# Will this change to a Trainium2 kernel pass its check?

The kernel runs 3 model parts in a row (whispe, codegen350, persimmon) on the 8 cores of one Trainium2 chip. It is written with Tile and Bass and kept as a source tree under src/, which a build step joins into one file. The check builds it, runs it in the instruction-level simulator with the race detector on, and compares the outputs with a reference. The source before the change passes.

## The change

~~~diff
--- a/src/common/consts.py
+++ b/src/common/consts.py
@@ -52,11 +52,13 @@
         rest = (np.arange(P) % HEAD >= ROT).astype(np.float32)[:, None]
         table = nc.inline_tensor(np.concatenate([PARTS[n]() for n in REST] + [rest], axis=1), name="const_table")
         raw, self.tile, self.rest = kit.sb("consts.raw"), kit.sb("consts"), kit.sb("rest")
-        kit.stream.fetch(raw, [(raw[:], table[:, :])], nc.scalar)
-        nc.gpsimd.tensor_copy(self.tile[:], raw[:, :WIDE])
-        nc.gpsimd.tensor_copy(self.rest[:], raw[:, WIDE:])
+        kit.stream.fetch(raw, [(raw[:], table[:, :])], nc.sync)
+        self.raw = raw
         at = 0
         for name, n in REST.items():
             setattr(self, name, self.tile[:, at : at + n])
             at += n
+    def cast_rest(self, kit):
+        kit.nc.gpsimd.tensor_copy(self.tile[:], self.raw[:, :WIDE])
+        kit.nc.gpsimd.tensor_copy(self.rest[:], self.raw[:, WIDE:])
 
--- a/src/common/exchange.py
+++ b/src/common/exchange.py
@@ -1,4 +1,5 @@
 from src.common.dims import GROUPS
+from src.common.order import wait_for
 class Channel:
     def __init__(self, kit, outs, sems, stream=None):
         self.kit = kit
@@ -9,12 +10,14 @@
         return self
     def __exit__(self, *args):
         return self.guard.__exit__(*args)
-    def _send(self, dst, src, **how):
+    def _send(self, dst, src, gate=None, **how):
         sem = self.free.pop(0)
         inc = self.cc.remote_dma_broadcast_einops(dst, src, remote_sem=sem, **how)
+        if gate is not None:
+            wait_for(self.kit, self.cc.last_trigger, gate, "the DMA engines are another exchange's")
         return self.cc.wait_inc(sem, inc, acquire=[dst])
-    def gather(self, dst, src, pattern):
-        return self._send(dst, src, repeat=pattern)
+    def gather(self, dst, src, pattern, gate=None):
+        return self._send(dst, src, gate, repeat=pattern)
     def swap(self, dst, src, pattern):
         return self._send(dst, src, rearrange=pattern)
 def gather(kit, dst, src, pattern, stream=None):
--- a/src/common/norms.py
+++ b/src/common/norms.py
@@ -8,8 +8,21 @@
     nc.vector.bn_aggr(mv[lo:hi, 0:2], raw[lo:hi])
     nc.vector.tensor_scalar(col(2), col(1), EPS, None, ALU.add)
     nc.vector.tensor_scalar(col(3), col(0), -1.0, None, ALU.mult)
-    nc.gpsimd.tensor_tensor(col(4), col(2), kit.consts.power[lo:hi, :], ALU.pow)
-    nc.gpsimd.tensor_tensor(col(5), col(3), col(4), ALU.mult)
+    return root(kit, mv, lo, hi)
+def stats_act(kit, name, x, junk, lo, hi):
+    nc = kit.nc
+    mv, n = kit.sb(name + ".mv"), x.shape[1]
+    col = lambda i: mv[lo:hi, i : i + 1]
+    nc.scalar.activation(junk, x, ACTF.Identity, accum_out=col(0))
+    nc.gpsimd.tensor_scalar(col(3), col(0), -1.0 / n, None, ALU.mult)
+    nc.scalar.activation(junk, x, ACTF.Square, bias=col(3), accum_out=col(1))
+    nc.gpsimd.tensor_scalar(col(2), col(1), 1.0 / n, EPS, ALU.mult, ALU.add)
+    nc.gpsimd.tensor_scalar(col(0), col(3), -1.0, None, ALU.mult)
+    return root(kit, mv, lo, hi)
+def root(kit, mv, lo, hi):
+    col = lambda i: mv[lo:hi, i : i + 1]
+    kit.nc.gpsimd.tensor_tensor(col(4), col(2), kit.consts.power[lo:hi, :], ALU.pow)
+    kit.nc.gpsimd.tensor_tensor(col(5), col(3), col(4), ALU.mult)
     return col(0), col(4), col(5)
 def halves(x):
     return [x[:, c : c + COLS] for c in range(0, x.shape[1], COLS)]
--- a/src/common/vecs.py
+++ b/src/common/vecs.py
@@ -1,27 +1,26 @@
 from src.common.arena import Buf
 from src.common.dims import BF16, F32, P
-def bufs(first, last):
-    return [Buf("rows", (P, P), BF16, first, first), Buf("cols", (P, P), F32, first, last), Buf("cols16", (P, P), BF16, first, last)]
+def bufs(group, first, last):
+    return [Buf(f"{group}.rows", (P, P), BF16, first, first), Buf(f"{group}.cols", (P, P), F32, first, last), Buf(f"{group}.cols16", (P, P), BF16, first, last)]
 class Vecs:
-    def __init__(self, kit, names):
-        self.kit, self.at, n = kit, {}, 0
+    def __init__(self, kit, group, names):
+        self.kit, self.group, self.at, self.n = kit, group, {}, 0
         for name in names:
             count = kit.ins[name].shape[0] // P
-            self.at[name] = (n, count)
-            n += count
-        assert n <= P
-        self.n = n
-    def load(self):
-        self.rows = self.kit.sb("rows")
+            self.at[name] = (self.n, count)
+            self.n += count
+        assert self.n <= P
+    def load(self, queue):
+        self.rows = self.kit.sb(f"{self.group}.rows")
         pairs = []
         for name, (at, count) in self.at.items():
             pairs.append((self.rows[at : at + count, :], self.kit.ins[name].rearrange("(r c) -> r c", c=P)))
-        self.kit.stream.fetch(self.rows, pairs, self.kit.nc.scalar)
-    def turn(self, eye, bank):
+        self.kit.stream.fetch(self.rows, pairs, queue)
+    def turn(self, bank):
         nc, n = self.kit.nc, self.n
         ps = self.kit.ps("vecs.turn", [bank], (P, P), dtype=BF16)
-        nc.tensor.transpose(ps[:, :n], self.rows[:n, :], eye[:n, :n])
-        self.cols, self.cols16 = self.kit.sb("cols"), self.kit.sb("cols16")
+        nc.tensor.transpose(ps[:, :n], self.rows[:n, :], self.kit.consts.eye[:n, :n])
+        self.cols, self.cols16 = self.kit.sb(f"{self.group}.cols"), self.kit.sb(f"{self.group}.cols16")
         nc.vector.tensor_copy(self.cols[:, :n], ps[:, :n])
         nc.vector.tensor_copy(self.cols16[:, :n], ps[:, :n])
     def col(self, name, k=0):
@@ -34,4 +33,13 @@
     def col16(self, name, k=0):
         at, _ = self.at[name]
         return self.cols16[:, at + k : at + k + 1]
+class Groups:
+    def __init__(self, groups):
+        self.home = {name: g for g in groups for name in g.at}
+    def col(self, name, k=0):
+        return self.home[name].col(name, k)
+    def span(self, name):
+        return self.home[name].span(name)
+    def col16(self, name, k=0):
+        return self.home[name].col16(name, k)
 
--- a/src/persimmon/enter.py
+++ b/src/persimmon/enter.py
@@ -4,11 +4,6 @@
 from src.common.norms import center, center_act, stats
 from src.persimmon.config import IN
 FLIP = (6, 7)
-def load(kit):
-    live = kit.live
-    live.y1 = kit.sb("y1")
-    kit.nc.gpsimd.memset(live.y1[0:OWN, WIDTH:IN], 0.0)
-    kit.nc.sync.dma_start(out=live.y1[2 * OWN : 2 * OWN + 1, :], in_=kit.ins["persimmon_b_down"].rearrange("(o c) -> o c", o=1))
 def run(kit):
     nc, live = kit.nc, kit.live
     lo, hi = OWN, 2 * OWN
--- a/src/schedule.py
+++ b/src/schedule.py
@@ -1,4 +1,5 @@
 from contextlib import ExitStack
+from concourse import mybir
 from src.codegen350 import angles, plan as plan2
 from src.codegen350 import attend as attend2, config as config2, down as down2, enter as enter2, finish as finish2, qkv as qkv2, up as up2
 from src.common import consts, softmax, stream, vecs
@@ -7,12 +8,13 @@
 from src.common.exchange import Channel
 from src.common.kit import Kit
 from src.persimmon import config as config3, down as down3, enter as enter3, finish as finish3, merge, plan as plan3, up as up3
-from src.whispe import attend, config, ffn, finish, norm_a, out_proj, plan, qkv
+from src.whispe import attend, begin, config, ffn, finish, out_proj, plan
 STAGES = plan.STAGES + plan2.STAGES + plan3.STAGES
 FIRST, LAST = STAGES[0], STAGES[-1]
 SHARED = [
     *consts.bufs(FIRST, LAST),
-    *vecs.bufs(FIRST, LAST),
+    *vecs.bufs("vecs1", FIRST, plan.FFN),
+    *vecs.bufs("vecs2", FIRST, LAST),
     Buf("y0", (config.ROWS + 1, WIDTH), BF16, FIRST, plan2.FINISH),
     Buf("y0all", (config.ROWS, CORES, WIDTH), BF16, plan2.ENTER, plan2.DOWN),
     Buf("y1", (config2.ROWS + 1, config3.IN), BF16, FIRST, LAST),
@@ -28,33 +30,23 @@
         second(kit)
         third(kit)
 def first(kit):
-    ins = kit.ins
-    kit.consts = consts.Consts(kit)
-    norm_a.load(kit)
-    kit.vecs = vecs.Vecs(kit, config.COLUMNS + config2.COLUMNS + config3.COLUMNS)
-    kit.vecs.load()
-    kit.stream.pump(1)
-    kit.consts.load_rest(kit)
-    kit.live.b_v = kit.sb("whispe.b_v")
-    kit.nc.scalar.dma_start(out=kit.live.b_v[:], in_=ins["whispe_b_v"][:].partition_broadcast(128))
-    softmax.prepare(kit, "whispe", kit.nc.gpsimd.memset)
-    kit.stream.pump(4)
-    kit.vecs.turn(kit.consts.eye, 0)
-    for part in range(2):
-        norm_a.run(kit, part)
-        qkv.run(kit, part)
-    out_proj.load(kit)
-    finish.load(kit)
-    enter3.load(kit)
-    kit.stream.pump(5)
+    tc, engines = kit.tc, mybir.EngineType
+    groups = [vecs.Vecs(kit, "vecs1", config.COLUMNS), vecs.Vecs(kit, "vecs2", config2.COLUMNS + config3.COLUMNS)]
+    kit.vecs = vecs.Groups(groups)
+    with tc.manual_schedule(engines={engines.SP, engines.PE, engines.Activation, engines.DVE, engines.Pool}):
+        kit.consts = consts.Consts(kit)
+        begin.loads(kit, *groups)
+        begin.run(kit, groups[0])
+        kit.consts.cast_rest(kit)
+        groups[1].turn(0)
     attend.run(kit)
+    angles.load(kit)
     out_proj.residual(kit)
     out_proj.run(kit)
     kit.stream.pump(9, gate=kit.live.gate1)
-    angles.load(kit)
     out_proj.keep(kit)
+    angles.run(kit, (2, 3))
     ffn.run(kit)
-    angles.run(kit, (2, 3))
     kit.stream.pump(3)
 def second(kit):
     live = kit.live
@@ -62,9 +54,9 @@
     live.mix, live.hid, live.got = kit.sb("codegen350.mix"), kit.sb("codegen350.hid"), {}
     enter2.run(kit)
     finish.run(kit)
-    finish.store(kit)
     qkv2.turned(kit, qkv2.K, (0, 1))
     kit.stream.pump(8, gate=live.gate2)
+    finish.store(kit, live.gate2)
     qkv2.turned(kit, qkv2.Q, (1,))
     qkv2.values(kit)
     attend2.scores(kit, 1)
--- /dev/null
+++ b/src/whispe/begin.py
@@ -0,0 +1,35 @@
+from src.common import softmax
+from src.whispe import norm_a, out_proj, qkv
+from src.whispe.config import BLOCKS, TILES
+def loads(kit, first, rest):
+    nc = kit.nc
+    norm_a.load(kit)
+    first.load(nc.sync)
+    kit.stream.pump(1)
+    b_v = kit.live.b_v = kit.sb("whispe.b_v")
+    kit.stream.fetch(b_v, [(b_v[:], kit.ins["whispe_b_v"][:].partition_broadcast(128))], nc.sync)
+    kit.consts.load_rest(kit)
+    rest.load(nc.sync)
+    kit.stream.pump(2)
+    out_proj.load(kit)
+    kit.stream.pump(7)
+def run(kit, first):
+    nc = kit.nc
+    softmax.prepare(kit, "whispe", nc.vector.memset)
+    cols, banks = {}, {}
+    for t in range(TILES + 1):
+        if t < TILES:
+            cols[t] = norm_a.sums(kit, t)
+        if t == 1:
+            first.turn(0)
+        if t > 0:
+            j = (t - 1) // norm_a.PER
+            if (t - 1) % norm_a.PER == 0:
+                banks[j] = norm_a.banks_of(kit, j)
+            norm_a.flip(kit, t - 1, cols[t - 1], banks[j])
+        if t > 1 and t % norm_a.PER == 0:
+            norm_a.put(kit, j, banks[j])
+        if t > 2 and t % norm_a.PER == 1:
+            qkv.run(kit, j - 1)
+    qkv.run(kit, BLOCKS - 1)
+
--- a/src/whispe/config.py
+++ b/src/whispe/config.py
@@ -4,7 +4,6 @@
 BLOCKS = TOKENS // BLOCK
 ROWS = BLOCKS * OWN
 TILES = TOKENS // P
-PART = 3 * P
 HIDDEN = 4096
 CHUNK = 512
 CHUNKS = HIDDEN // CHUNK
--- a/src/whispe/finish.py
+++ b/src/whispe/finish.py
@@ -1,16 +1,14 @@
 from src.common.dims import BLOCK, COLS, CORES, OWN
-from src.common.exchange import gather
+from src.common.exchange import Channel
 from src.whispe.config import BLOCKS, ROWS
-def load(kit):
-    kit.live.y0 = kit.sb("y0")
-    kit.nc.sync.dma_start(out=kit.live.y0[ROWS : ROWS + 1, :], in_=kit.ins["codegen350_b_down"].rearrange("(o c) -> o c", o=1))
 def run(kit):
     nc, live = kit.nc, kit.live
     nc.scalar.copy(live.y0[:ROWS, :COLS], live.down[0][:])
     nc.vector.tensor_copy(live.y0[:ROWS, COLS:], live.down[1][:])
-def store(kit):
+def store(kit, gate):
     every = kit.sb("y0all")
-    gather(kit, every[:], kit.live.y0[:ROWS, :], "R p c -> S p R c", stream="out")
+    with Channel(kit, [every[:]], 1, stream="out") as channel:
+        channel.gather(every[:], kit.live.y0[:ROWS, :], "R p c -> S p R c", gate)
     out = kit.outs[0]
     for j in range(BLOCKS):
         rows = out[j * BLOCK : (j + 1) * BLOCK, :].rearrange("(r i) c -> i r c", r=CORES)
--- a/src/whispe/norm_a.py
+++ b/src/whispe/norm_a.py
@@ -1,29 +1,33 @@
-from src.common.dims import ACTF, ALU, BF16, KT, P
-from src.common.norms import center, halves, stats
-from src.whispe.config import PART, TILES
-PER = PART // P
+from src.common.dims import ACTF, ALU, BF16, BLOCK, KT, P
+from src.common.norms import center, center_act, halves, stats, stats_act
+from src.whispe.config import TILES
+PER = BLOCK // P
+BANKS = ((4, 5), (6, 7))
+ON_ACT = (1, 3)
 def load(kit):
     x, nc = kit.ins["whispe_x"], kit.nc
-    kit.live.x = []
-    for t in range(TILES):
-        tile = kit.sb("whispe.x")
+    kit.live.x = [kit.sb("whispe.x") for _ in range(TILES)]
+    for t, tile in enumerate(kit.live.x):
         kit.stream.fetch(tile, [(tile[:], x[t * P : (t + 1) * P, :])], nc.scalar if t % 2 else nc.sync)
-        kit.live.x.append(tile)
     kit.live.h = kit.sb("whispe.h")
-def run(kit, part):
+def sums(kit, t):
+    x = kit.live.x[t]
+    if t in ON_ACT:
+        return stats_act(kit, "whispe.ln", x[:], kit.sb("whispe.n")[:], 0, P)
+    return stats(kit, "whispe.ln", halves(x[:]), 0, P)
+def flip(kit, t, cols, banks):
+    nc, n = kit.nc, kit.sb("whispe.n")
+    (center_act if t in ON_ACT else center)(kit, n[:], kit.live.x[t][:], cols)
+    for k in range(KT):
+        nc.tensor.transpose(banks[k // 4][:, k % 4, t % PER * P : (t % PER + 1) * P], n[:, k * P : (k + 1) * P], kit.consts.eye)
+def banks_of(kit, j):
+    return [kit.ps("whispe.turn", [b], (P, 4, BLOCK), dtype=BF16) for b in BANKS[j % 2]]
+def put(kit, j, banks):
     nc, live = kit.nc, kit.live
-    pair = [kit.ps("whispe.turn", [4 + b], (P, 2, PART), dtype=BF16) for b in range(KT // 2)]
-    for i in range(PER):
-        t = part * PER + i
-        cols = stats(kit, "whispe.ln", halves(live.x[t][:]), 0, P)
-        n = kit.sb("whispe.n")
-        center(kit, n[:], live.x[t][:], cols)
-        for k in range(KT):
-            nc.tensor.transpose(pair[k // 2][:, k % 2, i * P : (i + 1) * P], n[:, k * P : (k + 1) * P], kit.consts.eye)
     for k in range(KT):
-        out, src = live.h[:, k, part * PART : (part + 1) * PART], pair[k // 2][:, k % 2, :]
+        out, src = live.h[:, k, j * BLOCK : (j + 1) * BLOCK], banks[k // 4][:, k % 4, :]
         g, b = kit.vecs.col("whispe_g_a", k), kit.vecs.col("whispe_b_a", k)
-        if k // 2 == 3:
+        if k // 4:
             nc.vector.tensor_scalar(out, src, g, b, ALU.mult, ALU.add)
         else:
             nc.scalar.activation(out, src, ACTF.Identity, bias=b, scale=g)
--- a/src/whispe/out_proj.py
+++ b/src/whispe/out_proj.py
@@ -7,11 +7,15 @@
 def load(kit):
     nc, live = kit.nc, kit.live
     live.xo, live.hi, live.lo = kit.sb("whispe.xo"), kit.sb("whispe.hi"), kit.sb("whispe.lo")
+    live.y0, live.y1 = kit.sb("y0"), kit.sb("y1")
     pid = nc.sync.partition_id()
-    for j in range(BLOCKS):
-        nc.sync.dma_start(out=live.xo[j * OWN : (j + 1) * OWN, :], in_=kit.ins["whispe_x"][bass.ds(pid * OWN + j * BLOCK, OWN), :])
-    for tile, name in ((live.xo, "whispe_b_o"), (live.hi, "whispe_b_down")):
-        nc.sync.dma_start(out=tile[ROWS : ROWS + 1, :], in_=kit.ins[name].rearrange("(o c) -> o c", o=1))
+    row = lambda name: kit.ins[name].rearrange("(o c) -> o c", o=1)
+    pairs = [(live.xo[j * OWN : (j + 1) * OWN, :], kit.ins["whispe_x"][bass.ds(pid * OWN + j * BLOCK, OWN), :]) for j in range(BLOCKS)]
+    kit.stream.fetch(live.xo, pairs + [(live.xo[ROWS : ROWS + 1, :], row("whispe_b_o"))], nc.sync)
+    kit.stream.fetch(live.hi, [(live.hi[ROWS : ROWS + 1, :], row("whispe_b_down"))], nc.sync)
+    kit.stream.fetch(live.y0, [(live.y0[ROWS : ROWS + 1, :], row("codegen350_b_down"))], nc.sync)
+    kit.stream.fetch(live.y1, [(live.y1[2 * OWN : 2 * OWN + 1, :], row("persimmon_b_down"))], nc.sync)
+    nc.vector.memset(live.y1[0:OWN, WIDTH:], 0.0)
 def residual(kit):
     nc, live = kit.nc, kit.live
     live.out = [kit.ps("whispe.o", [b], (ROWS, COLS)) for b in OUT]
--- a/src/whispe/plan.py
+++ b/src/whispe/plan.py
@@ -6,7 +6,7 @@
 NORM, QKV, ATTEND, OUT, FFN, FINISH = STAGES
 BUFS = [
     Buf("whispe.x", (P, WIDTH), BF16, NORM, NORM, TILES),
-    Buf("whispe.n", (P, WIDTH), BF16, NORM, NORM, 3),
+    Buf("whispe.n", (P, WIDTH), BF16, NORM, NORM, 4),
     Buf("whispe.ln.raw", (P, 2, 6), F32, NORM, NORM, TILES),
     Buf("whispe.ln.mv", (P, 6), F32, NORM, NORM, TILES),
     Buf("whispe.h", (P, KT, TOKENS), BF16, NORM, QKV),
--- a/src/whispe/qkv.py
+++ b/src/whispe/qkv.py
@@ -1,24 +1,20 @@
-from src.common.dims import ACTF, ALU, HEAD, KT, P
+from src.common.dims import ACTF, ALU, BLOCK, HEAD, KT, P
 from src.common.softmax import ROWS
-from src.whispe.config import PART, TOKENS
 BANKS = (0, 1, 2, 3)
-def run(kit, part):
+def run(kit, j):
     nc, live = kit.nc, kit.live
     w = kit.stream.get("whispe.qkv")
     weight = lambda i, k: w[:, (i * KT + k) * P : (i * KT + k + 1) * P]
-    span = slice(part * PART, (part + 1) * PART)
+    span = slice(j * BLOCK, (j + 1) * BLOCK)
     for i, (dst, bias) in enumerate(((live.q, "whispe_b_q"), (live.k, "whispe_b_k"))):
-        ps = kit.ps("whispe.proj", BANKS, (P, PART))
+        ps = kit.ps("whispe.proj", BANKS, (P, BLOCK))
         for k in range(KT):
             nc.tensor.matmul(ps[:], lhsT=weight(i, k), rhs=live.h[:, k, span], start=k == 0, stop=k == KT - 1)
         col = kit.vecs.col(bias)
-        for h, (lo, hi) in enumerate(ROWS):
-            if i == 0:
-                nc.scalar.activation(dst[h][lo:hi, span], ps[lo:hi, :], ACTF.Identity, bias=col[lo:hi, :])
-            else:
-                nc.vector.tensor_scalar(dst[h][lo:hi, span], ps[lo:hi, :], col[lo:hi, :], None, ALU.add)
-    for i in range(PART // P):
-        t = part * (PART // P) + i
+        (alo, ahi), (blo, bhi) = ROWS
+        nc.scalar.activation(dst[0][alo:ahi, span], ps[alo:ahi, :], ACTF.Identity, bias=col[alo:ahi, :])
+        nc.vector.tensor_scalar(dst[1][blo:bhi, span], ps[blo:bhi, :], col[blo:bhi, :], None, ALU.add)
+    for t in range(BLOCK // P * j, BLOCK // P * (j + 1)):
         ps = kit.ps("whispe.proj", BANKS, (P, 2, HEAD))
         for k in range(KT):
             nc.tensor.matmul(ps[:], lhsT=live.h[:, k, t * P : (t + 1) * P], rhs=weight(2, k), start=k == 0, stop=k == KT - 1)
~~~

## Review

The diff sends new fetches through kit.stream.fetch and moves the early pumps of src/schedule.py into src/whispe/begin.py with the counts 1, 2 and 7. This look asks how src/common/stream.py waits, counts semaphores, places tiles and orders pumped loads.

~~~text
$ cat -n src/common/stream.py | sed -n '1,80p'
1	from dataclasses import dataclass
2	from src.common.arena import Buf
3	from src.common.dims import BF16, P
4	from src.common.order import wait_for
5	SLOT = 4096
6	SLOTS = 16
7	SEMS = 12
8	TICKS = 16
9	@dataclass
10	class Load:
11	    name: str
12	    last: str
13	    views: list
14	def bufs(loads, first):
15	    return [Buf(f"ring{s}", (P, SLOT), BF16, first, loads[s::SLOTS][-1].last) for s in range(SLOTS)]
16	class Stream:
17	    def __init__(self, kit, loads):
18	        self.kit, self.slots, self.loads, self.next, self.ring = kit, {}, loads, 0, 0
19	        self.sems = [kit.tc.alloc_semaphore(f"stream{i}") for i in range(SEMS)]
20	    def fetch(self, tile, pairs, queue, gate=None):
21	        sem = self.sems[self.ring % SEMS]
22	        self.ring += 1
23	        with self.kit.tc.tile_critical(name="fetch", done={(sem, TICKS * len(pairs)): [tile[:]]}) as section:
24	            for out, view in pairs:
25	                queue.dma_start(out=out, in_=view).then_inc(sem, TICKS)
26	        if gate is not None:
27	            wait_for(self.kit, section, gate, "the exchange has the DMA engines")
28	    def pump(self, count, gate=None):
29	        for load in self.loads[self.next : self.next + count]:
30	            slot, at, pairs = self.kit.arena.take(f"ring{self.next % SLOTS}"), 0, []
31	            for view in load.views:
32	                n = 1
33	                for x in view.shape[1:]:
34	                    n *= x
35	                dst = slot[:, at : at + n]
36	                if len(view.shape) == 3:
37	                    dst = dst.rearrange("p (a b) -> p a b", a=view.shape[1])
38	                pairs.append((dst, view))
39	                at += n
40	            assert at <= SLOT, load.name
41	            self.fetch(slot, pairs, self.kit.nc.sync, gate)
42	            gate = None
43	            self.slots[load.name] = slot
44	            self.next += 1
45	    def get(self, name):
46	        return self.slots[name]
~~~

stream.py lines 19 to 25 show 12 semaphores reused in turn by each fetch, and line 30 takes ring slots from the arena. The diff rewrites first() in src/schedule.py. This look asks for the shared buffers, the order of calls and the pump counts in that file.

~~~text
$ cat -n src/schedule.py | sed -n '1,80p'
1	from contextlib import ExitStack
2	from src.codegen350 import angles, plan as plan2
3	from src.codegen350 import attend as attend2, config as config2, down as down2, enter as enter2, finish as finish2, qkv as qkv2, up as up2
4	from src.common import consts, softmax, stream, vecs
5	from src.common.arena import Buf
6	from src.common.dims import BF16, COLS, CORES, WIDTH
7	from src.common.exchange import Channel
8	from src.common.kit import Kit
9	from src.persimmon import config as config3, down as down3, enter as enter3, finish as finish3, merge, plan as plan3, up as up3
10	from src.whispe import attend, config, ffn, finish, norm_a, out_proj, plan, qkv
11	STAGES = plan.STAGES + plan2.STAGES + plan3.STAGES
12	FIRST, LAST = STAGES[0], STAGES[-1]
13	SHARED = [
14	    *consts.bufs(FIRST, LAST),
15	    *vecs.bufs(FIRST, LAST),
16	    Buf("y0", (config.ROWS + 1, WIDTH), BF16, FIRST, plan2.FINISH),
17	    Buf("y0all", (config.ROWS, CORES, WIDTH), BF16, plan2.ENTER, plan2.DOWN),
18	    Buf("y1", (config2.ROWS + 1, config3.IN), BF16, FIRST, LAST),
19	    Buf("y1all", (config2.ROWS, CORES, WIDTH), BF16, plan3.ENTER, LAST),
20	]
21	def run(tc, ins, outs):
22	    with ExitStack() as stack:
23	        loads = config.loads(ins) + config2.loads(ins) + config3.loads(ins)
24	        bufs = SHARED + stream.bufs(loads, FIRST) + plan.BUFS + plan2.BUFS + plan3.BUFS
25	        kit = Kit(tc, ins, outs, bufs, STAGES, loads)
26	        kit.arena.open(stack)
27	        first(kit)
28	        second(kit)
29	        third(kit)
30	def first(kit):
31	    ins = kit.ins
32	    kit.consts = consts.Consts(kit)
33	    norm_a.load(kit)
34	    kit.vecs = vecs.Vecs(kit, config.COLUMNS + config2.COLUMNS + config3.COLUMNS)
35	    kit.vecs.load()
36	    kit.stream.pump(1)
37	    kit.consts.load_rest(kit)
38	    kit.live.b_v = kit.sb("whispe.b_v")
39	    kit.nc.scalar.dma_start(out=kit.live.b_v[:], in_=ins["whispe_b_v"][:].partition_broadcast(128))
40	    softmax.prepare(kit, "whispe", kit.nc.gpsimd.memset)
41	    kit.stream.pump(4)
42	    kit.vecs.turn(kit.consts.eye, 0)
43	    for part in range(2):
44	        norm_a.run(kit, part)
45	        qkv.run(kit, part)
46	    out_proj.load(kit)
47	    finish.load(kit)
48	    enter3.load(kit)
49	    kit.stream.pump(5)
50	    attend.run(kit)
51	    out_proj.residual(kit)
52	    out_proj.run(kit)
53	    kit.stream.pump(9, gate=kit.live.gate1)
54	    angles.load(kit)
55	    out_proj.keep(kit)
56	    ffn.run(kit)
57	    angles.run(kit, (2, 3))
58	    kit.stream.pump(3)
59	def second(kit):
60	    live = kit.live
61	    softmax.prepare(kit, "codegen350", kit.nc.gpsimd.memset)
62	    live.mix, live.hid, live.got = kit.sb("codegen350.mix"), kit.sb("codegen350.hid"), {}
63	    enter2.run(kit)
64	    finish.run(kit)
65	    finish.store(kit)
66	    qkv2.turned(kit, qkv2.K, (0, 1))
67	    kit.stream.pump(8, gate=live.gate2)
68	    qkv2.turned(kit, qkv2.Q, (1,))
69	    qkv2.values(kit)
70	    attend2.scores(kit, 1)
71	    qkv2.turned(kit, qkv2.Q, (0,))
72	    attend2.weigh(kit, 1)
73	    attend2.scores(kit, 0)
74	    attend2.weigh(kit, 0)
75	    up2.run(kit, 1)
76	    down2.run(kit, 1)
77	    merge.run(kit)
78	    up2.run(kit, 0)
79	    finish2.run(kit, 1)
80	    enter3.run(kit)
~~~

The ring slots and every kit.sb tile come from the arena that stream.py lines 2 and 30 name, and the diff changes Buf entries for rows, cols, whispe.n, vecs1 and vecs2. This look asks how src/common/arena.py places buffers by their first and last stage, and what take checks.

~~~text
$ cat -n src/common/arena.py | sed -n '1,70p'
1	from dataclasses import dataclass
2	from math import prod
3	from src.common.dims import BANK, BF16, F32
4	LIMIT = 204 * 1024
5	@dataclass(frozen=True)
6	class Buf:
7	    name: str
8	    shape: tuple
9	    dtype: object
10	    first: str
11	    last: str
12	    count: int = 1
13	    @property
14	    def bytes(self):
15	        size = prod(self.shape[1:]) * (2 if self.dtype is BF16 else 4)
16	        return -(-size // 32) * 32
17	def plan(bufs, stages):
18	    at = {s: i for i, s in enumerate(stages)}
19	    slots = [(b, i) for b in bufs for i in range(b.count)]
20	    slots.sort(key=lambda x: (-(at[x[0].last] - at[x[0].first] + 1) * x[0].bytes, x[0].name, x[1]))
21	    placed, out = [], {}
22	    for b, i in slots:
23	        lo, hi = at[b.first], at[b.last]
24	        assert lo <= hi, b
25	        taken = sorted((o, o + n) for o, n, l, h in placed if l <= hi and lo <= h)
26	        off = 0
27	        for s, e in taken:
28	            if off + b.bytes <= s:
29	                break
30	            off = max(off, e)
31	        placed.append((off, b.bytes, lo, hi))
32	        out[b.name, i] = off
33	    top = max(o + n for o, n, _, _ in placed)
34	    assert top <= LIMIT, f"the plan needs {top} bytes per partition"
35	    return out
36	class Arena:
37	    def __init__(self, tc, bufs, stages):
38	        self.bufs = {b.name: b for b in bufs}
39	        assert len(self.bufs) == len(bufs)
40	        self.offsets = plan(bufs, stages)
41	        self.turn = {}
42	        self.tc = tc
43	    def open(self, stack):
44	        self.sbuf = stack.enter_context(self.tc.sbuf_pool(name="arena", bufs=1))
45	        self.psum = stack.enter_context(self.tc.psum_pool(name="banks", bufs=1))
46	        return self
47	    def take(self, name):
48	        b = self.bufs[name]
49	        n = self.turn[name] = self.turn.get(name, -1) + 1
50	        return self.sbuf.tile(list(b.shape), b.dtype, name=f"{name}_{n}".replace(".", "_"), offset=self.offsets[name, n % b.count])
51	    def bank(self, name, index, shape, dtype=F32):
52	        n = self.turn[name] = self.turn.get(name, -1) + 1
53	        return self.psum.tile(list(shape), dtype, name=f"{name}_{n}".replace(".", "_"), offset=index * BANK)
54	    def turn_of(self, name, banks, shape, dtype=F32):
55	        n = self.turn.get(name, -1) + 1
56	        return self.bank(name, banks[n % len(banks)], shape, dtype)
~~~

arena.py lines 17 to 33 share bytes between buffers whose stage ranges do not meet, so a tile taken earlier than its first stage may land on a live one. The diff moves angles.load before out_proj.residual and angles.run before ffn.run. This look asks what src/codegen350/angles.py takes, reads and writes.

~~~text
$ cat -n src/codegen350/angles.py | sed -n '1,50p'
1	from src.codegen350.config import TILES, TOKENS
2	from src.common.consts import ROT
3	from src.common.dims import ACTF, BF16, P
4	N = ROT // 2
5	def load(kit):
6	    kit.live.angles = kit.sb("codegen350.angles")
7	    for i, name in enumerate(("cos", "sin")):
8	        kit.nc.sync.dma_start(out=kit.live.angles[:, i], in_=kit.ins["codegen350_" + name].rearrange("(a p) i -> p a i", p=P))
9	def run(kit, banks):
10	    nc, live = kit.nc, kit.live
11	    flat = kit.sb("codegen350.turned")
12	    for i, name in enumerate(("cos", "sin")):
13	        ps = kit.ps("codegen350.turn", banks[:1], (N, TOKENS), dtype=BF16)
14	        for a in range(TILES):
15	            nc.tensor.transpose(ps[:, a * P : (a + 1) * P], live.angles[:, i, a, :], kit.consts.eye)
16	        nc.vector.tensor_copy(flat[:, i, :], ps[:])
17	        wide = kit.ps("codegen350.spread", banks[1:], (P, TOKENS))
18	        nc.tensor.matmul(wide[:], lhsT=kit.consts.spread[:N, :], rhs=flat[:, i, :], start=True, stop=True)
19	        out = kit.sb("codegen350." + name)
20	        bias = kit.consts.rest[:] if name == "cos" else 0.0
21	        nc.scalar.activation(out[:], wide[:], ACTF.Identity, bias=bias)
22	        setattr(live, name, out)
~~~

arena.py lines 18 to 25 decide sharing by the first and last stages of a Buf, and schedule.py lines 54 and 57 hold the old angles calls. This look asks for each Buf entry and each STAGES line in src/, to see which tiles may share bytes.

~~~text
$ grep -rnE 'Buf\(|STAGES =|= STAGES' src
src/schedule.py:11:STAGES = plan.STAGES + plan2.STAGES + plan3.STAGES
src/schedule.py:12:FIRST, LAST = STAGES[0], STAGES[-1]
src/schedule.py:16:    Buf("y0", (config.ROWS + 1, WIDTH), BF16, FIRST, plan2.FINISH),
src/schedule.py:17:    Buf("y0all", (config.ROWS, CORES, WIDTH), BF16, plan2.ENTER, plan2.DOWN),
src/schedule.py:18:    Buf("y1", (config2.ROWS + 1, config3.IN), BF16, FIRST, LAST),
src/schedule.py:19:    Buf("y1all", (config2.ROWS, CORES, WIDTH), BF16, plan3.ENTER, LAST),
src/common/vecs.py:4:    return [Buf("rows", (P, P), BF16, first, first), Buf("cols", (P, P), F32, first, last), Buf("cols16", (P, P), BF16, first, last)]
src/common/stream.py:15:    return [Buf(f"ring{s}", (P, SLOT), BF16, first, loads[s::SLOTS][-1].last) for s in range(SLOTS)]
src/common/consts.py:37:    out = [Buf("eye.raw", (P, P), F32, first, first), Buf("consts.raw", (P, WIDE + 1), F32, first, first)]
src/common/consts.py:38:    out += [Buf("eye", (P, P), BF16, first, last), Buf("consts", (P, WIDE), BF16, first, last)]
src/common/consts.py:39:    return out + [Buf("rest", (P, 1), F32, first, last), Buf("ones", (P, P), BF16, first, last), Buf("power", (P, 1), F32, first, last)]
src/whispe/plan.py:5:STAGES = ["whispe.norm", "whispe.qkv", "whispe.attend", "whispe.out", "whispe.ffn", "whispe.finish"]
src/whispe/plan.py:6:NORM, QKV, ATTEND, OUT, FFN, FINISH = STAGES
src/whispe/plan.py:8:    Buf("whispe.x", (P, WIDTH), BF16, NORM, NORM, TILES),
src/whispe/plan.py:9:    Buf("whispe.n", (P, WIDTH), BF16, NORM, NORM, 3),
src/whispe/plan.py:10:    Buf("whispe.ln.raw", (P, 2, 6), F32, NORM, NORM, TILES),
src/whispe/plan.py:11:    Buf("whispe.ln.mv", (P, 6), F32, NORM, NORM, TILES),
src/whispe/plan.py:12:    Buf("whispe.h", (P, KT, TOKENS), BF16, NORM, QKV),
src/whispe/plan.py:13:    Buf("whispe.b_v", (P, P), BF16, NORM, QKV),
src/whispe/plan.py:14:    *[Buf(f"whispe.{x}{h}", (P, TOKENS), BF16, NORM, ATTEND) for x in "qk" for h in range(2)],
src/whispe/plan.py:15:    Buf("whispe.v", (P, TILES, 2, PITCH), BF16, NORM, ATTEND),
src/whispe/plan.py:16:    Buf("whispe.neg", (P, 2), BF16, ATTEND, ATTEND, 6),
src/whispe/plan.py:17:    Buf("whispe.p", (P, 2, BLOCK), BF16, ATTEND, ATTEND, 12),
src/whispe/plan.py:18:    Buf("whispe.rec", (P, 2, 1), F32, ATTEND, ATTEND, 4),
src/whispe/plan.py:19:    Buf("whispe.rows", (P, 2, P), BF16, ATTEND, ATTEND, 2),
src/whispe/plan.py:20:    Buf("whispe.mix", (P, CORES, ROWS), BF16, ATTEND, OUT),
src/whispe/plan.py:21:    Buf("whispe.mixed", (P, CORES, ROWS), BF16, ATTEND, OUT),
src/whispe/plan.py:22:    Buf("whispe.xo", (ROWS + 1, WIDTH), BF16, NORM, OUT),
src/whispe/plan.py:23:    Buf("whispe.hi", (ROWS + 1, WIDTH), BF16, NORM, FFN),
src/whispe/plan.py:24:    Buf("whispe.lo", (ROWS, WIDTH), BF16, NORM, FFN),
src/whispe/plan.py:25:    Buf("whispe.lnm.raw", (ROWS, 2, 6), F32, OUT, OUT),
src/whispe/plan.py:26:    Buf("whispe.lnm.mv", (ROWS, 6), F32, OUT, OUT),
src/whispe/plan.py:27:    Buf("whispe.n2", (ROWS, WIDTH), BF16, OUT, OUT),
src/whispe/plan.py:28:    Buf("whispe.h2", (P, KT, ROWS), BF16, OUT, FFN),
src/whispe/plan.py:29:    Buf("whispe.hid", (P, 4, ROWS), BF16, FFN, FFN, 3),
src/persimmon/plan.py:4:STAGES = ["persimmon.enter", "persimmon.up", "persimmon.down", "persimmon.finish"]
src/persimmon/plan.py:5:ENTER, UP, DOWN, FINISH = STAGES
src/persimmon/plan.py:7:    Buf("persimmon.half", (P, HIDDEN), F32, "codegen350.down", UP, 2),
src/persimmon/plan.py:8:    Buf("persimmon.w", (P, KT, HIDDEN), BF16, "codegen350.down", UP),
src/persimmon/plan.py:9:    Buf("persimmon.bias", (P, HT), F32, "codegen350.down", UP),
(75 lines in all)
~~~

angles.py lines 6 to 19 show that load takes codegen350.angles and run takes turned, cos and sin; the grep listed whispe and shared stages but cut off before src/codegen350/plan.py. This look asks from which stage those four tiles are placed, since both calls now come earlier.

~~~text
$ cat -n src/codegen350/plan.py | sed -n '1,45p'
1	from src.codegen350.config import BLOCKS, HT, ROWS, TILES, TOKENS
2	from src.common.arena import Buf
3	from src.common.consts import ROT
4	from src.common.dims import BF16, BLOCK, CORES, F32, KT, P, WIDTH
5	from src.common.heads import PITCH
6	STAGES = ["codegen350.enter", "codegen350.qkv", "codegen350.attend", "codegen350.up", "codegen350.down", "codegen350.finish"]
7	ENTER, QKV, ATTEND, UP, DOWN, FINISH = STAGES
8	BUFS = [
9	    Buf("codegen350.ln.raw", (ROWS, 2, 6), F32, ENTER, ENTER),
10	    Buf("codegen350.ln.mv", (ROWS, 6), F32, ENTER, ENTER),
11	    Buf("codegen350.n", (ROWS, WIDTH), BF16, ENTER, ENTER),
12	    Buf("codegen350.own", (P, KT, ROWS), BF16, ENTER, QKV),
13	    Buf("codegen350.h", (P, CORES, KT, ROWS), BF16, ENTER, DOWN),
14	    Buf("codegen350.angles", (P, 2, TILES, ROT // 2), BF16, ENTER, ENTER),
15	    Buf("codegen350.turned", (ROT // 2, 2, TOKENS), BF16, ENTER, ENTER),
16	    Buf("codegen350.cos", (P, TOKENS), BF16, ENTER, DOWN),
17	    Buf("codegen350.sin", (P, TOKENS), BF16, ENTER, DOWN),
18	    Buf("codegen350.byc", (P, TOKENS), BF16, QKV, DOWN, 2),
19	    Buf("codegen350.bys", (P, TOKENS), BF16, QKV, DOWN, 2),
20	    Buf("codegen350.flat", (P, TOKENS), BF16, QKV, QKV),
21	    *[Buf(f"codegen350.{x}{h}", (P, TOKENS), BF16, ENTER, DOWN) for x in "qk" for h in range(2)],
22	    Buf("codegen350.v", (P, TILES, 2, PITCH), BF16, ENTER, DOWN),
23	    Buf("codegen350.neg", (P, 2), BF16, ATTEND, DOWN, 4),
24	    Buf("codegen350.p", (P, 2, BLOCK), BF16, ATTEND, DOWN, 6),
25	    Buf("codegen350.rec", (P, 2, 1), F32, ATTEND, DOWN, 4),
26	    Buf("codegen350.rows", (P, 2, P), BF16, ATTEND, DOWN, 2),
27	    Buf("codegen350.mix", (P, BLOCKS, BLOCK), BF16, ATTEND, DOWN),
28	    Buf("codegen350.hid", (P, HT, BLOCKS, BLOCK), BF16, UP, DOWN),
29	    Buf("codegen350.part", (P, 2, WIDTH), BF16, DOWN, FINISH, 2),
30	    Buf("codegen350.got", (P, 2, WIDTH), BF16, DOWN, FINISH, 2),
31	]
~~~

schedule.py lines 50 to 58 place the angles calls next to attend, out_proj and ffn, and the diff adds tile fetches in src/whispe/out_proj.py. This look asks for the tiles and banks that residual, run and keep take there, where gate1 comes from, and whether they meet banks 2 and 3.

~~~text
$ cat -n src/whispe/out_proj.py | sed -n '1,60p'
1	import concourse.bass as bass
2	from src.common.dims import ALU, BLOCK, COLS, KT, OWN, WIDTH
3	from src.common.flip import flip_rows, gain_bias
4	from src.common.norms import center, center_act, stats
5	from src.whispe.config import BLOCKS, ROWS
6	OUT, FLIP = (0, 1), (2, 3)
7	def load(kit):
8	    nc, live = kit.nc, kit.live
9	    live.xo, live.hi, live.lo = kit.sb("whispe.xo"), kit.sb("whispe.hi"), kit.sb("whispe.lo")
10	    pid = nc.sync.partition_id()
11	    for j in range(BLOCKS):
12	        nc.sync.dma_start(out=live.xo[j * OWN : (j + 1) * OWN, :], in_=kit.ins["whispe_x"][bass.ds(pid * OWN + j * BLOCK, OWN), :])
13	    for tile, name in ((live.xo, "whispe_b_o"), (live.hi, "whispe_b_down")):
14	        nc.sync.dma_start(out=tile[ROWS : ROWS + 1, :], in_=kit.ins[name].rearrange("(o c) -> o c", o=1))
15	def residual(kit):
16	    nc, live = kit.nc, kit.live
17	    live.out = [kit.ps("whispe.o", [b], (ROWS, COLS)) for b in OUT]
18	    for n, ps in enumerate(live.out):
19	        rhs = live.xo[: ROWS + 1, n * COLS : (n + 1) * COLS]
20	        nc.tensor.matmul(ps[:], lhsT=kit.consts.pick3[: ROWS + 1, :], rhs=rhs, start=True, stop=False, skip_group_check=True)
21	def run(kit):
22	    nc, live = kit.nc, kit.live
23	    for n, ps in enumerate(live.out):
24	        for k in range(KT):
25	            w = kit.stream.get(f"whispe.o{k // (KT // 2)}").rearrange("p (k c) -> p k c", c=WIDTH)
26	            rhs = w[:, k % (KT // 2), n * COLS : (n + 1) * COLS]
27	            mm = nc.tensor.matmul(ps[:], lhsT=live.mixed[:, k, :], rhs=rhs, start=False, stop=k == KT - 1, skip_group_check=True)
28	            live.gate1 = mm if n == k == 0 else live.gate1
29	    cols = stats(kit, "whispe.lnm", [ps[:] for ps in live.out], 0, ROWS)
30	    n2 = kit.sb("whispe.n2")
31	    center(kit, n2[:, :COLS], live.out[0][:], cols)
32	    center_act(kit, n2[:, COLS:], live.out[1][:], cols)
33	    flipped = flip_rows(kit, "whispe.flip", FLIP, n2, 0, ROWS, kit.consts.eye)
34	    live.h2 = kit.sb("whispe.h2")
35	    gain_bias(kit, live.h2, flipped, "whispe_g_m", "whispe_b_m")
36	def keep(kit):
37	    nc, live = kit.nc, kit.live
38	    for n, ps in enumerate(live.out):
39	        cols = slice(n * COLS, (n + 1) * COLS)
40	        nc.scalar.copy(live.hi[:ROWS, cols], ps[:])
41	        nc.vector.tensor_tensor(live.lo[:, cols], ps[:], live.hi[:ROWS, cols], ALU.subtract)
~~~

codegen350/plan.py lines 14 to 17 place angles, turned, cos and sin from stage codegen350.enter, so they may lie on whispe.xo, hi, lo, h2, hid or ring slots; after the diff run precedes ffn.run. Closing this needs real offsets. This look asks for the numeric sizes used by those Buf entries.

~~~text
$ grep -rnE '^(P|KT|WIDTH|OWN|BLOCK|COLS|CORES|PITCH|HIDDEN|HT|ROWS|TILES|TOKENS|ROT|HEAD|IN|WIDE|BLOCKS|BANK|REST|CHUNKS|P, [A-Z, ]+|[A-Z]+, [A-Z, ]+) = ' src
src/schedule.py:12:FIRST, LAST = STAGES[0], STAGES[-1]
src/common/dims.py:2:P = 128
src/common/dims.py:3:CORES = 8
src/common/dims.py:5:BLOCK = 256
src/common/dims.py:6:OWN = BLOCK // CORES
src/common/dims.py:8:WIDTH = 1024
src/common/dims.py:9:KT = WIDTH // P
src/common/dims.py:10:HEAD = 64
src/common/dims.py:11:COLS = 512
src/common/dims.py:12:BANK = 2048
src/common/consts.py:5:ROT = 32
src/common/consts.py:34:REST = {n: w for n, w in WIDTHS.items() if n != "eye"}
src/common/consts.py:35:WIDE = sum(REST.values())
src/common/softmax.py:3:ROWS = ((0, HEAD), (HEAD, P))
src/common/heads.py:4:PITCH = HEAD + 2
src/whispe/config.py:3:TOKENS = 768
src/whispe/config.py:4:BLOCKS = TOKENS // BLOCK
src/whispe/config.py:5:ROWS = BLOCKS * OWN
src/whispe/config.py:6:TILES = TOKENS // P
src/whispe/config.py:8:HIDDEN = 4096
src/whispe/config.py:10:CHUNKS = HIDDEN // CHUNK
src/whispe/plan.py:6:NORM, QKV, ATTEND, OUT, FFN, FINISH = STAGES
src/whispe/ffn.py:3:UP, DOWN = (4, 5), (6, 7)
src/whispe/out_proj.py:6:OUT, FLIP = (0, 1), (2, 3)
src/persimmon/config.py:3:IN = 2048
src/persimmon/config.py:4:HIDDEN = 1024
src/persimmon/config.py:5:HT = HIDDEN // P
src/persimmon/plan.py:5:ENTER, UP, DOWN, FINISH = STAGES
src/persimmon/finish.py:3:BANK = 0
src/codegen350/config.py:3:TOKENS = 512
src/codegen350/config.py:4:BLOCKS = TOKENS // BLOCK
src/codegen350/config.py:5:ROWS = BLOCKS * OWN
src/codegen350/config.py:6:TILES = TOKENS // P
src/codegen350/config.py:7:HIDDEN = 512
src/codegen350/config.py:8:HT = HIDDEN // P
src/codegen350/plan.py:7:ENTER, QKV, ATTEND, UP, DOWN, FINISH = STAGES
src/codegen350/qkv.py:4:PROJ, TURN = (2, 3), (4, 5)
src/codegen350/qkv.py:5:Q, K, V = range(3)
~~~

arena.py line 20 orders buffers by stage count times bytes, so entries that begin at codegen350.down also compete with cos and sin; the grep over Buf entries cut off after src/persimmon/plan.py line 9. This look asks for the sizes and stages of the other persimmon tiles.

~~~text
$ cat -n src/persimmon/plan.py | sed -n '1,40p'
1	from src.common.arena import Buf
2	from src.common.dims import BF16, BLOCK, COLS, CORES, F32, KT, OWN, P, WIDTH
3	from src.persimmon.config import HIDDEN, HT, IN
4	STAGES = ["persimmon.enter", "persimmon.up", "persimmon.down", "persimmon.finish"]
5	ENTER, UP, DOWN, FINISH = STAGES
6	BUFS = [
7	    Buf("persimmon.half", (P, HIDDEN), F32, "codegen350.down", UP, 2),
8	    Buf("persimmon.w", (P, KT, HIDDEN), BF16, "codegen350.down", UP),
9	    Buf("persimmon.bias", (P, HT), F32, "codegen350.down", UP),
10	    Buf("persimmon.ln.raw", (2 * OWN, 2, 6), F32, ENTER, ENTER),
11	    Buf("persimmon.ln.mv", (2 * OWN, 6), F32, ENTER, ENTER),
12	    Buf("persimmon.n", (2 * OWN, WIDTH), BF16, ENTER, ENTER),
13	    Buf("persimmon.own", (P, KT, OWN), BF16, ENTER, UP),
14	    Buf("persimmon.h", (P, CORES, KT, OWN), BF16, ENTER, UP),
15	    Buf("persimmon.r", (P, BLOCK), F32, UP, UP, 3),
16	    Buf("persimmon.hid", (P, HT, BLOCK), BF16, UP, DOWN),
17	    Buf("persimmon.part", (P, 2, COLS), BF16, DOWN, FINISH, 4),
18	    Buf("persimmon.got", (P, 2, COLS), BF16, DOWN, FINISH, 4),
19	    Buf("y2", (P, COLS), BF16, DOWN, FINISH),
20	    Buf("y2all", (P, CORES, COLS), BF16, DOWN, FINISH),
21	]
~~~

stream.py line 15 ends each ring slot at the last stage of its last load, and line 30 uses slot next modulo 16; the number and stages of loads decide where cos and sin may lie. This look asks how the three config files build that list of loads.

~~~text
$ grep -rnE 'Load\(|loads\(|loads \+?=|return loads|return \[|for .* in range\((HALVES|CHUNKS|UPS|DOWNS|N|[A-Z]+ // [A-Z0-9]+|[248])\)\]' src
src/schedule.py:23:        loads = config.loads(ins) + config2.loads(ins) + config3.loads(ins)
src/common/vecs.py:4:    return [Buf("rows", (P, P), BF16, first, first), Buf("cols", (P, P), F32, first, last), Buf("cols16", (P, P), BF16, first, last)]
src/common/stream.py:15:    return [Buf(f"ring{s}", (P, SLOT), BF16, first, loads[s::SLOTS][-1].last) for s in range(SLOTS)]
src/common/softmax.py:17:    live.q = [kit.sb(f"{name}.q{h}") for h in range(2)]
src/common/softmax.py:18:    live.k = [kit.sb(f"{name}.k{h}") for h in range(2)]
src/common/heads.py:71:    tiles = [keys_pass(kit, a, j, h) for h in range(2)]
src/common/norms.py:15:    return [x[:, c : c + COLS] for c in range(0, x.shape[1], COLS)]
src/whispe/config.py:14:def loads(ins):
src/whispe/config.py:16:    out = [Load("whispe.qkv", "whispe.qkv", [k_tiles("w_q"), k_tiles("w_k"), k_tiles("w_v")])]
src/whispe/config.py:18:    out += [Load(f"whispe.o{h}", "whispe.out", [w_o[:, h * KT // 2 : (h + 1) * KT // 2, :]]) for h in range(2)]
src/whispe/config.py:22:        out.append(Load(f"whispe.up{c}", "whispe.ffn", [up[:, :, c * CHUNK : (c + 1) * CHUNK]]))
src/whispe/config.py:23:        out.append(Load(f"whispe.down{c}", "whispe.ffn", [down[:, c * per : (c + 1) * per, :]]))
src/whispe/norm_a.py:15:    pair = [kit.ps("whispe.turn", [4 + b], (P, 2, PART), dtype=BF16) for b in range(KT // 2)]
src/whispe/plan.py:14:    *[Buf(f"whispe.{x}{h}", (P, TOKENS), BF16, NORM, ATTEND) for x in "qk" for h in range(2)],
src/persimmon/config.py:9:def loads(ins):
src/persimmon/config.py:13:    out = [Load(f"persimmon.up{u}", "persimmon.enter", [up[:, h + PAIR * u : h + PAIR * (u + 1), :] for h in (0, half)]) for u in range(half // PAIR)]
src/persimmon/config.py:14:    return out + [Load(f"persimmon.down{u}", "persimmon.down", [down[:, PAIR * u : PAIR * (u + 1), :]]) for u in range(HT // PAIR)]
src/persimmon/finish.py:7:    kit.live.got3 = [kit.sb("persimmon.got") for _ in range(IN // COLS)]
src/persimmon/finish.py:8:    return [t[:] for t in (*kit.live.got3, kit.live.y2all)]
src/build.py:152:        return [x.decode() for x in lines]
src/codegen350/config.py:13:def loads(ins):
src/codegen350/config.py:15:    return [
src/codegen350/config.py:16:        Load("codegen350.qkvo", "codegen350.down", [k_tiles("w_q"), k_tiles("w_k"), k_tiles("w_v"), k_tiles("w_o")]),
src/codegen350/config.py:17:        Load("codegen350.up", "codegen350.down", [k_tiles("w_up")]),
src/codegen350/config.py:18:        Load("codegen350.down", "codegen350.down", [k_tiles("w_down")]),
src/codegen350/plan.py:21:    *[Buf(f"codegen350.{x}{h}", (P, TOKENS), BF16, ENTER, DOWN) for x in "qk" for h in range(2)],
~~~

The configs give load 14, whispe.down5, to ring14, last stage whispe.ffn. arena.py first fit puts ring14 at 106496..114688 and, beside n and own, turned at 109568..111616 and angles at 111616..111872. The diff takes angles, then ring14, then turned. This look asks how Tile orders overlapping slots: by program order, and after which release.

~~~text
$ grep -rnE '[Oo]verlap|[Dd]eadlock|[Pp]rogram order|released? |[Cc]ycle of' docs
(library or docs, not printed)
~~~

The docs grep pointed to docs/trainium-docs/programming-models/02-tile.md lines 48 and 62: overlapping tiles placed by offset get waits ordered by first write. In the diff, angles is written, then ring14, then turned. This look asks which accesses an overlapping tile's first write waits for, and what closes such a wait into a deadlock.

~~~text
$ cat -n docs/trainium-docs/programming-models/02-tile.md | sed -n '40,68p'
(library or docs, not printed)
~~~

02-tile.md line 48 answers: an overlapping tile's first write waits for the last use of tiles written earlier on its bytes. Here ring14 waits for angles, turned waits for ring14, and the sine transposes of angles wait for the cosine copy into turned. Left open: stream.py's reuse of 12 semaphores, the manual schedule, the new norm path and the gated exchange. Does the build report this cycle?

## Verdict

1. The change writes codegen350.angles before pump(9) and calls angles.run before ffn.run. Before, pump(9) came first and angles.run followed ffn.run (schedule.py 53-57), so angles and turned both waited in one direction for ring14's readers.
2. arena.py 20-32: rings 10-13, 6-9 and 3-5 fill 0..90112. At codegen350.enter y0all takes 90112..106496; persimmon.w (106496..122880) begins only at codegen350.down. The 8192-byte rings 0, 1 and 14 start at 90112, 98304 and 106496, so ring14 is 106496..114688. In the same gap at enter, n (2048), own (1024), turned (2048) and angles (256) follow: turned 109568..111616, angles 111616..111872. The width of the constants was not read; they last for every stage, so they likely leave this gap alone.
3. Load 14, whispe.down5, fills ring14 for whispe.ffn (whispe/config.py 22-23, stream.py 15 and 30).
4. 02-tile.md 48 orders overlapping tiles by first write: ring14's fetch waits for the last read of angles (angles.py 15, sin). That transpose needs the same bank as cos (line 13), hence the cos copy into turned (line 16). The first write of turned waits for ring14's last read in ffn, which needs ring14's fetch. The cycle closes.
5. Open and weighed lower: semaphore reuse in stream.py 21, manual-schedule engine order, the statistics path, the gated send.

Forecast: deadlock.

## The check

~~~text
tile_stack_whispe_codegen350_persimmon.py: 39 modules, 1176 lines
E   concourse.bass_interp.DeadlockException: Deadlock detected!
E   Tile ring14_0_911 (needed by I-2411, InstRemoteWaitInc from src/common/stream.py:23) is waiting for a slot of tag 'offset=106496 bytes=8192 bufs=1 align_bytes=32' of pool 'arena' (bufs=1); live tiles on the bytes of that tag's free slots: codegen350_angles_0_837.
E   Tile y0all_0_1475 (needed by I-1477, InstRemoteDMABroadcastHostgenTriggerAnt from src/common/exchange.py:8) is waiting for a slot of tag 'offset=90112 bytes=16384 bufs=1 align_bytes=32' of pool 'arena' (bufs=1); live tiles on the bytes of that tag's free slots: ring0_1_921, ring1_1_926.
E   Tile codegen350_h_0_1398 (needed by I-1399, InstRemoteDMABroadcastHostgenTriggerAnt from src/common/exchange.py:8) is waiting for a slot of tag 'offset=126976 bytes=8192 bufs=1 align_bytes=32' of pool 'arena' (bufs=1); all of that tag's slots are held by ring2_1_931.
E   Tile codegen350_turn_1_951 (needed by I-952, InstMatmult from src/codegen350/angles.py:15) is waiting for a slot of tag 'offset=4096 bytes=2048 bufs=1 align_bytes=32' of pool 'banks' (bufs=1); all of that tag's slots are held by codegen350_turn_0_941.
E   If the tiles on a line above must be live at the same time, raise bufs= for their tag or give some of them another tag.
E   If tiles on the same bytes must be live at the same time, give one of them other bytes, for example with offset= or a larger ring window.
Core 0 deadlocked waiting for tile slot ring14_0_911 (space=SB, bytes=1048576, tag=Some("offset=106496 bytes=8192 bufs=1 align_bytes=32_arena_95")) in I-2411
Core 0 deadlocked waiting for tile slot y0all_0_1475 (space=SB, bytes=2097152, tag=Some("offset=90112 bytes=16384 bufs=1 align_bytes=32_arena_95")) in I-1477
Core 0 deadlocked waiting for tile slot codegen350_h_0_1398 (space=SB, bytes=1048576, tag=Some("offset=126976 bytes=8192 bufs=1 align_bytes=32_arena_95")) in I-1399
Core 0 deadlocked waiting for tile slot codegen350_turn_1_951 (space=PSUM, bytes=262144, tag=Some("offset=4096 bytes=2048 bufs=1 align_bytes=32_banks_98")) in I-952
(cores stuck: [0]; every core's waits and its program are in check.log)
1 failed
~~~

## Finding the cause

The message shows ring14 at offset 106496 held off by codegen350_angles_0 and codegen350_turn_1 held off by codegen350_turn_0. Starting angles and turned at a stage at which ring14 is still in use keeps them off its bytes. Line 34 of arena.py caps the total; this look asks the width of the constants.

~~~text
$ cat -n src/common/consts.py | sed -n '1,64p'
1	import numpy as np
2	from src.common.arena import Buf
3	from src.common.dims import BF16, CORES, F32, HALF, HEAD, OWN, P
4	MASKED = -(2.0**100)
5	ROT = 32
6	def _pick(n):
7	    out = np.zeros((P, n), np.float32)
8	    out[:n] = np.eye(n)
9	    out[n] = 1.0
10	    return out
11	def _turn():
12	    out = np.zeros((P, P), np.float32)
13	    for m in range(P):
14	        if m % HEAD < ROT:
15	            out[m ^ 1, m] = 1.0 if m % 2 else -1.0
16	    return out
17	def _spread():
18	    out = np.zeros((P, P), np.float32)
19	    for m in range(P):
20	        if m % HEAD < ROT:
21	            out[m % HEAD // 2, m] = 1.0
22	    return out
23	def _fold():
24	    out = np.zeros((P, 2, OWN), np.float32)
25	    for c in range(CORES):
26	        for r in range(HALF):
27	            out[c * HALF + r, 0, r] = out[c * HALF + r, 1, HALF + r] = 1.0
28	    return out.reshape(P, 2 * OWN)
29	def _mask():
30	    return np.where(np.arange(P)[:, None] >= np.arange(P)[None, :], 0.0, MASKED).astype(np.float32)
31	PARTS = {"eye": lambda: np.eye(P, dtype=np.float32), "pick3": lambda: _pick(3 * OWN), "pick2": lambda: _pick(2 * OWN)}
32	PARTS |= {"turn": _turn, "mask": _mask, "spread": _spread, "fold": _fold}
33	WIDTHS = {"eye": P, "pick3": 3 * OWN, "pick2": 2 * OWN, "turn": P, "mask": P, "spread": P, "fold": 2 * OWN}
34	REST = {n: w for n, w in WIDTHS.items() if n != "eye"}
35	WIDE = sum(REST.values())
36	def bufs(first, last):
37	    out = [Buf("eye.raw", (P, P), F32, first, first), Buf("consts.raw", (P, WIDE + 1), F32, first, first)]
38	    out += [Buf("eye", (P, P), BF16, first, last), Buf("consts", (P, WIDE), BF16, first, last)]
39	    return out + [Buf("rest", (P, 1), F32, first, last), Buf("ones", (P, P), BF16, first, last), Buf("power", (P, 1), F32, first, last)]
40	class Consts:
41	    def __init__(self, kit):
42	        nc = kit.nc
43	        raw, tile = kit.sb("eye.raw"), kit.sb("eye")
44	        kit.stream.fetch(raw, [(raw[:], nc.inline_tensor(PARTS["eye"](), name="eye_table")[:, :])], nc.scalar)
45	        nc.gpsimd.tensor_copy(tile[:], raw[:])
46	        self.eye = tile[:]
47	        self.ones, self.power = kit.sb("ones"), kit.sb("power")
48	        nc.vector.memset(self.ones[:], 1.0)
49	        nc.vector.memset(self.power[:], -0.5)
50	    def load_rest(self, kit):
51	        nc = kit.nc
52	        rest = (np.arange(P) % HEAD >= ROT).astype(np.float32)[:, None]
53	        table = nc.inline_tensor(np.concatenate([PARTS[n]() for n in REST] + [rest], axis=1), name="const_table")
54	        raw, self.tile, self.rest = kit.sb("consts.raw"), kit.sb("consts"), kit.sb("rest")
55	        kit.stream.fetch(raw, [(raw[:], table[:, :])], nc.sync)
56	        self.raw = raw
57	        at = 0
58	        for name, n in REST.items():
59	            setattr(self, name, self.tile[:, at : at + n])
60	            at += n
61	    def cast_rest(self, kit):
62	        kit.nc.gpsimd.tensor_copy(self.tile[:], self.raw[:, :WIDE])
63	        kit.nc.gpsimd.tensor_copy(self.rest[:], self.raw[:, WIDE:])
~~~

angles.py lines 6, 11 and 19 take the four tiles. This look asks where else in src/ live.angles, live.cos and live.sin are read, so that the new range covers those readers.

~~~text
$ grep -rnE 'live\.(angles|cos|sin)\b|codegen350\.(angles|turned|cos|sin)|angles\.(load|run)' src
src/schedule.py:43:    angles.load(kit)
src/schedule.py:48:    angles.run(kit, (2, 3))
src/codegen350/angles.py:6:    kit.live.angles = kit.sb("codegen350.angles")
src/codegen350/angles.py:8:        kit.nc.sync.dma_start(out=kit.live.angles[:, i], in_=kit.ins["codegen350_" + name].rearrange("(a p) i -> p a i", p=P))
src/codegen350/angles.py:11:    flat = kit.sb("codegen350.turned")
src/codegen350/angles.py:15:            nc.tensor.transpose(ps[:, a * P : (a + 1) * P], live.angles[:, i, a, :], kit.consts.eye)
src/codegen350/plan.py:14:    Buf("codegen350.angles", (P, 2, TILES, ROT // 2), BF16, ENTER, ENTER),
src/codegen350/plan.py:15:    Buf("codegen350.turned", (ROT // 2, 2, TOKENS), BF16, ENTER, ENTER),
src/codegen350/plan.py:16:    Buf("codegen350.cos", (P, TOKENS), BF16, ENTER, DOWN),
src/codegen350/plan.py:17:    Buf("codegen350.sin", (P, TOKENS), BF16, ENTER, DOWN),
src/codegen350/qkv.py:22:    nc.vector.tensor_tensor(byc[:, :n], ps[:], live.cos[:, span], ALU.mult)
src/codegen350/qkv.py:23:    nc.vector.tensor_tensor(bys[:, :n], ps[:], live.sin[:, span], ALU.mult)
~~~

consts.py lines 33 to 35 give WIDE as 96+64+128+128+128+64 = 608, so consts takes 1216 bytes and starts after y0. The grep shows transposes reading angles in angles.py line 15, and live.cos and live.sin in qkv.py lines 22 to 23; their range still ends at codegen350.down. This run asks whether starting the four tiles in whispe stages removes the cycle.

The message names ring14_0 (offset 106496, 8192 bytes) waiting for codegen350_angles_0, and codegen350_turn_1, needed at angles.py line 15, waiting for codegen350_turn_0. codegen350/plan.py lines 14 and 15 let angles and turned begin at codegen350.enter, so arena.py lines 25 to 32 lay both on ring14, which ends at whispe.ffn. schedule.py line 43 now writes angles before the pump fills ring14, and line 48 writes turned before ffn.run reads it. ring14 waits for the sine transpose of angles; that waits for the bank held until the cosine copy into turned; that copy waits for ring14's readers in ffn. The move of angles.load ahead of pump(9) in schedule.py sets it off, because the stage ranges did not move with it.

~~~diff
--- a/src/codegen350/plan.py
+++ b/src/codegen350/plan.py
@@ -11,10 +11,10 @@
     Buf("codegen350.n", (ROWS, WIDTH), BF16, ENTER, ENTER),
     Buf("codegen350.own", (P, KT, ROWS), BF16, ENTER, QKV),
     Buf("codegen350.h", (P, CORES, KT, ROWS), BF16, ENTER, DOWN),
-    Buf("codegen350.angles", (P, 2, TILES, ROT // 2), BF16, ENTER, ENTER),
-    Buf("codegen350.turned", (ROT // 2, 2, TOKENS), BF16, ENTER, ENTER),
-    Buf("codegen350.cos", (P, TOKENS), BF16, ENTER, DOWN),
-    Buf("codegen350.sin", (P, TOKENS), BF16, ENTER, DOWN),
+    Buf("codegen350.angles", (P, 2, TILES, ROT // 2), BF16, "whispe.out", "whispe.ffn"),
+    Buf("codegen350.turned", (ROT // 2, 2, TOKENS), BF16, "whispe.out", "whispe.ffn"),
+    Buf("codegen350.cos", (P, TOKENS), BF16, "whispe.out", DOWN),
+    Buf("codegen350.sin", (P, TOKENS), BF16, "whispe.out", DOWN),
     Buf("codegen350.byc", (P, TOKENS), BF16, QKV, DOWN, 2),
     Buf("codegen350.bys", (P, TOKENS), BF16, QKV, DOWN, 2),
     Buf("codegen350.flat", (P, TOKENS), BF16, QKV, QKV),
~~~

The build likely finds no cycle, since ring14 and the angle tiles no longer share bytes and the plan likely stays below the limit. The run then likely passes, with the early loads and the early angles kept; the semaphore reuse in stream.py remains the least certain point.

~~~text
tile_stack_whispe_codegen350_persimmon.py: 39 modules, 1176 lines
Relative error of output 0 in the simulator: 3.338e-03
Relative error of output 1 in the simulator: 4.806e-03
Relative error of output 2 in the simulator: 5.596e-03
1 passed
~~~

## Why

src/codegen350/plan.py started angles and turned at codegen350.enter, so src/common/arena.py laid both on ring14's bytes; the change calls angles.load before pump(9) fills ring14 and angles.run before ffn.run. By 02-tile.md line 48, the first write of a tile placed with offset= comes after the last use of every tile written before it on shared bytes. The build's deadlock message shows ring14_0 waiting for codegen350_angles_0 and codegen350_turn_1 for codegen350_turn_0; the closing link, turned waiting for ring14's read in ffn, is derived, not named. With angles, turned, cos and sin started at whispe.out the check passed; the run does not isolate one of the four. Here ranges from codegen350.enter held with angles.load after that pump and angles.run after ffn.run and failed with both earlier; both earlier held with ranges from whispe.out.

Read before the verdict: src/common/stream.py:1-80, src/schedule.py:1-80, src/common/arena.py:1-70, src/codegen350/angles.py:1-50, src/codegen350/plan.py:1-45, src/whispe/out_proj.py:1-60, src/persimmon/plan.py:1-40, docs/trainium-docs/programming-models/02-tile.md:40-68.
